# Will this change to a Trainium2 kernel pass its check?

The kernel runs 3 model parts in a row (glmedge, zamba, falcon3) on the 8 cores of one Trainium2 chip. It is written with Tile and Bass and kept as a source tree under src/, which a build step joins into one file. The check builds it, runs it in the instruction-level simulator with the race detector on, and compares the outputs with a reference. The source before the change passes.

## The change

~~~diff
--- a/src/common/exchange.py
+++ b/src/common/exchange.py
@@ -5,7 +5,7 @@
 SMALL = Place("small_x", 0)
 GROUP = [list(range(CORES))]
 LANES = 24
-LATENCY = 9000
+LATENCY = 7500
 def sums(view):
     return view[..., OWN:ROW].bitcast(F32)
 def words(view):
--- a/src/common/residual.py
+++ b/src/common/residual.py
@@ -2,20 +2,15 @@
 from src.common.exchange import sums
 from src.common.norms import sum_squares
 from src.common.transposes import turn
-from src.common.types import ALU, BF16, CORES, F32, OWN, P, TILES
+from src.common.types import ALU, BF16, CORES, OWN, P, TILES
 X1, ROUNDED, X2, X3 = Place("resid", 0, 1024, TILES), Place("resid", 3072, 512, TILES), Place("resid", 3072), Place("resid", 0)
 SENT, JUNK = Place("resid", 4608, 544, TILES), Place("resid", 6240)
-PARTIAL, TOTAL = Place("partial", 0, 4128, 2), Place("temp_a", 8192)
-def add_parts(k, parts, on_pe=True):
-    if on_pe:
-        bank = k.arena.single("parts")
-        for r in range(CORES):
-            k.nc.tensor.matmul(bank[:, :OWN], k.consts.ident[:], parts[:, r, :OWN], start=r == 0, stop=r == CORES - 1)
-        return bank[:, :OWN]
-    total = k.arena.tile(TOTAL, [P, OWN], F32, "total")
-    for r in range(1, CORES):
-        k.nc.gpsimd.tensor_tensor(total[:], total[:] if r > 1 else parts[:, 0, :OWN], parts[:, r, :OWN], ALU.add)
-    return total[:]
+PARTIAL = Place("partial", 0, 4128, 2)
+def add_parts(k, parts):
+    bank = k.arena.single("parts")
+    for r in range(CORES):
+        k.nc.tensor.matmul(bank[:, :OWN], k.consts.ident[:], parts[:, r, :OWN], start=r == 0, stop=r == CORES - 1)
+    return bank[:, :OWN]
 def send_turned(k, i, x, gain):
     nc = k.nc
     sent = k.arena.tile(SENT, [P, OWN + 2], BF16, "sent", i)
--- a/src/common/stream.py
+++ b/src/common/stream.py
@@ -3,7 +3,7 @@
 from src.common.arena import Place
 from src.common.types import BF16, P
 DEPTH, RUN = 16, 512
-SHORT = 3
+SHORT = 4
 RATE = 400.0
 BEHIND = mybir.DependencyInfo(mybir.DependencyClass.Sync, mybir.DependencyReason.DATA)
 class Stream:
@@ -12,7 +12,6 @@
         self.ring = [k.tc.alloc_semaphore(f"stream_{n}") for n in range(DEPTH)]
         self.short = [k.tc.alloc_semaphore(f"short_{n}") for n in range(SHORT)]
         self.mark = None
-        self.behind = None
     def load(self, tile, *pieces, run=RUN, ring=None):
         ring = ring or self.ring
         sem = ring[self.turn % len(ring)]
@@ -23,22 +22,22 @@
         return section
     def add(self, label, tile, *pieces, run=RUN):
         self.queue.append((label, tile, pieces, run))
-    def _next(self):
+    def _next(self, follow=None):
         _, tile, pieces, run = self.queue.popleft()
         section = self.load(tile, *pieces, run=run, ring=self.short)
-        for name in {self.mark, self.behind} - {None}:
-            self.k.tc.add_manual_dep(section, name, BEHIND, reason="the stream follows PE, and lets a send pass")
-        self.behind = None
+        if follow:
+            self.k.tc.add_manual_dep(section, follow, BEHIND, reason="the stream follows PE, or lets a send pass")
         return sum(dst.nbytes() for dst, _ in pieces)
     def flow(self):
         while True:
-            yield self._next() / self.rate if self.queue else 500
-    def release(self, count):
-        for _ in range(count):
-            self._next()
+            yield self._next(self.mark) / self.rate if self.queue else 500
+    def release(self, count=None, behind=None):
+        for _ in range(count or len(self.queue)):
+            self._next(behind)
+            behind = None
     def need(self, label):
         while any(one[0] == label for one in self.queue):
-            self._next()
+            self._next(self.mark)
 class Weight:
     VIEWS = {"tile": "(n p) c -> p n c", "run": "(p n) c -> p n c", "pair": "(r p j) c -> p r j c"}
     def __init__(self, k, place, name, rows, columns, each, order="tile"):
--- a/src/falcon3/keys.py
+++ b/src/falcon3/keys.py
@@ -12,7 +12,7 @@
 def turn_keys(k, f, half):
     f.keys[half] = k.arena.tile(KEYS_T[half], [P, BATCH // 2, 2, CACHE], BF16, f"keys_t{half}")
     raw = [load_pair(k, f, half, n) for n in range(PAIRS)]
-    yield 15000
+    yield 20000
     for n in range(PAIRS):
         yield 3000
         bank = k.arena.single("keys_bank", BF16)[:].rearrange("p (n f) -> p n f", n=8)
--- a/src/glmedge/attention.py
+++ b/src/glmedge/attention.py
@@ -14,20 +14,21 @@
     probs = k.arena.tile(PROBS, [P, HEADS, 384], BF16, "probs", i)
     softmax(k, probs[:, :, :seen], scores[:, :, :seen], g.stat(4 + i, 4), SCALE)
     return probs
-def attend(k, g, i, on_act=lambda: None):
+def attend(k, g, i, on_act=lambda: None, on_dve=lambda: None):
     nc = k.nc
     turned = rotate(k, g, i)
-    yield 700
+    yield 500
     q_t = to_dimensions(k, g, i, turned)
-    yield 900
+    yield 500
     probs = probabilities(k, g, i, q_t)
     on_act()
-    yield 2700
+    yield 2000
     bank = k.arena.single("probs_t", BF16)[:].rearrange("p (n f) -> p n f", n=8)
     turn(nc, k.consts, bank, [probs[:, h, s * P : s * P + P] for s in range(i + 1) for h in range(HEADS)])
     probs_t = k.arena.tile(PROBS_T, [P, 6, P], BF16, "probs_t", i)
     nc.vector.tensor_copy(probs_t[:, : 2 * i + 2, :], bank[:, : 2 * i + 2, :])
-    yield 700
+    on_dve()
+    yield 500
     mix = k.arena.single("mix")
     for s in range(i + 1):
         both = probs_t[:, 2 * s : 2 * s + 2, :].rearrange("p h f -> p (h f)")
--- a/src/glmedge/plan.py
+++ b/src/glmedge/plan.py
@@ -5,7 +5,7 @@
 from src.glmedge.config import HIDDEN, NAME, THIRD
 WQ, WK, WV = Place("qkv", 0), Place("qkv", 8192), Place("qkv", 12288)
 WO, GATE_UP, DOWN = Place("wo", 0), Place("gate_up", 0, 2048, 24), Place("down", 0)
-X, X_OWN = Place("down", 0, 4096, TILES), Place("zin", 32768)
+X, X_OWN = Place("down", 0, 4096, TILES), Place("temp_a", 7680)
 COS, SIN, GAIN, GAIN_RAW = (Place("const", at) for at in (3456, 3648, 3840, 3904))
 STATS, FACTORS = Place("temp_b", 14080, 32, 16), Place("const", 4064, 32, TILES)
 QK, TURNED_QK, BY_COS, BY_SIN = (Place("temp_b", at) for at in (0, 1536, 2304, 3072))
@@ -51,13 +51,13 @@
         self.gain = k.arena.tile(GAIN, [P, KT], F32, "gain")
         load(raw, (raw[:], w["g_a"].rearrange("(p n) -> p n", p=P)))
         k.nc.vector.tensor_copy(self.gain[:], raw[:])
+        for tile, name in ((self.cos, "cos"), (self.sin, "sin")):
+            load(tile, (tile[:], w[name].rearrange("(i p) c -> p i c", p=P)))
         first, second = zip(*(tuple(weight.loads(w[name])) for weight, name in ((self.wq, "w_q"), (self.wk, "w_k"), (self.wv, "w_v"))))
         for tile, piece in (*first, *second):
             load(tile, piece)
-        load(self.x[1], (self.x[1][:], w["x"][P : 2 * P, :]))
-        for tile, name in ((self.cos, "cos"), (self.sin, "sin")):
-            load(tile, (tile[:], w[name].rearrange("(i p) c -> p i c", p=P)))
-        load(self.x[2], (self.x[2][:], w["x"][2 * P :, :]))
+        for i in range(1, TILES):
+            load(self.x[i], (self.x[i][:], w["x"][i * P : i * P + P, :]))
     def load_vectors(self):
         self.k.vectors.pair("g_m", self.w["g_m"])
     def load_own(self):
--- a/src/schedule.py
+++ b/src/schedule.py
@@ -8,42 +8,44 @@
 from src.zamba import chain, finish as zamba_finish, inproj, out
 from src.zamba.plan import Zamba
 ENGINES = {getattr(mybir.EngineType, name) for name in ("PE", "Activation", "DVE", "Pool", "SP")}
-MLP = ((0, 0), (1, 0), (0, 1), (2, 0), (1, 1), (2, 1), (0, 2), (1, 2), 0, (2, 2), 1, 2)
+MLP = ((0, 0), (1, 0), (2, 0), (0, 1), (1, 1), (2, 1), (0, 2), (1, 2), 0, (2, 2), 1, 2)
 def loads(k, g, z, f):
     k.tables.use(LOG_EXP)
     g.load_first()
     g.load_rest()
-    k.stream.release(2)
+    k.stream.release(4)
     k.read_rank()
     k.read_early_rank()
     for layer in (g, z, f):
         layer.load_vectors()
     k.vectors.load("pair")
     g.load_own()
-def attention_part(k, g):
-    loom, attend = k.loom, []
-    def turn_x(i, first_on_dve):
+def attention_part(k, g, z):
+    loom, attend, due = k.loom, [], k.exchange.due
+    def turn_x(i, *on_dve):
         for half in range(2):
-            prologue.turn_x(k, g, i, half, on_dve=first_on_dve == (half == 0))
-    turn_x(0, True)
+            prologue.turn_x(k, g, i, half, on_dve[half])
+    turn_x(0, True, False)
     prologue.squares(k, g, 0)
-    for i in range(3):
-        loom.weave(qkv.project(k, g, i), *attend)
-        squares = (lambda n: lambda: prologue.squares(k, g, n))(i + 1) if i < 2 else lambda: None
-        attend.append(Side(attention.attend(k, g, i, squares)))
-        attend[i].pass_time(0)
-        if i < 2:
-            turn_x(i + 1, False)
-        if i == 0:
-            k.vectors.take_pairs()
-    loom.until(lambda: attend[1].done, *attend)
-    loom.weave(wo.attention_out(k, g, 0), attend[2])
+    loom.weave(qkv.project(k, g, 0))
+    attend.append(Side(attention.attend(k, g, 0, lambda: prologue.squares(k, g, 1), lambda: turn_x(2, True, True))))
+    attend[0].pass_time(0)
+    turn_x(1, False, True)
+    loom.weave(qkv.project(k, g, 1), *attend)
+    loom.until(lambda: attend[0].done, *attend)
+    k.stream.release(4, behind=k.exchange.last)
+    attend.append(Side(attention.attend(k, g, 1, lambda: prologue.squares(k, g, 2))))
+    loom.weave(qkv.project(k, g, 2), *attend)
+    attend.append(Side(attention.attend(k, g, 2)))
+    k.vectors.take_pairs()
+    loom.reach(due["a", 0], *attend)
+    loom.weave(wo.attention_out(k, g, 0), attend[1])
     wo.second_norm(k, g, 0)
-    k.stream.release(4)
-    loom.until(lambda: attend[2].done, attend[2])
+    z.load_weights()
+    k.stream.release(behind=k.exchange.last)
+    loom.until(lambda: attend[1].done and attend[2].done, *attend)
     loom.weave(wo.attention_out(k, g, 1))
     wo.second_norm(k, g, 1)
-    k.stream.release(4)
     def last_tile():
         yield k.exchange.left(("a", 2))
         yield from wo.attention_out(k, g, 2, side=True)
@@ -52,8 +54,6 @@
     return Side(last_tile())
 def mlp_part(k, g, z, f, last):
     loom = k.loom
-    loom.stream.wait = 0
-    z.load_weights()
     def constants():
         while not last.done:
             yield 500
@@ -73,8 +73,6 @@
             sides.append(turns[step])
         else:
             loom.until(lambda: turns[step, 2].done, *sides)
-            k.stream.need("down")
-            k.stream.rate = 190.0
             loom.weave(mlp.down(k, g, step), *sides)
             sides.append(Side(finished(k, g, z, step)))
     return sides
@@ -129,8 +127,8 @@
     g, z, f = Glmedge(k), Zamba(k), Falcon3(k)
     with k.tc.manual_schedule(engines=ENGINES):
         loads(k, g, z, f)
-        sides = mlp_part(k, g, z, f, attention_part(k, g))
+        sides = mlp_part(k, g, z, f, attention_part(k, g, z))
         f.load_weights()
-        k.stream.rate = 240.0
+        k.loom.stream.wait = 0
         zamba_part(k, g, z, f, sides)
 
~~~

## Review

The diff moves X_OWN in src/glmedge/plan.py from zin 32768 to temp_a 7680 and reorders the first loads. What do the places, load_first, load_rest and load_own look like in that file, and when is X_OWN filled?

~~~text
$ cat -n src/glmedge/plan.py | sed -n '1,75p'
1	from concourse import bass
2	from src.common.arena import Place
3	from src.common.stream import Weight
4	from src.common.types import BF16, F32, KT, OWN, P, TILES, WIDTH
5	from src.glmedge.config import HIDDEN, NAME, THIRD
6	WQ, WK, WV = Place("qkv", 0), Place("qkv", 8192), Place("qkv", 12288)
7	WO, GATE_UP, DOWN = Place("wo", 0), Place("gate_up", 0, 2048, 24), Place("down", 0)
8	X, X_OWN = Place("down", 0, 4096, TILES), Place("zin", 32768)
9	COS, SIN, GAIN, GAIN_RAW = (Place("const", at) for at in (3456, 3648, 3840, 3904))
10	STATS, FACTORS = Place("temp_b", 14080, 32, 16), Place("const", 4064, 32, TILES)
11	QK, TURNED_QK, BY_COS, BY_SIN = (Place("temp_b", at) for at in (0, 1536, 2304, 3072))
12	V, K_T, Q_T = Place("temp_b", 3840, 256, TILES), Place("temp_b", 4608), Place("temp_b", 5376, 512, 2)
13	PROBS, PROBS_T, MIXED = Place("temp_b", 6400, 1536, 2), Place("temp_b", 9472, 1536, 2), Place("temp_b", 12544, 512, TILES)
14	SILU, HID, HID_T = Place("temp_a", 0, 512, 2), Place("temp_a", 1024, 512, 4), Place("temp_a", 3072, 1536, TILES)
15	class GateUp:
16	    def __init__(self, k):
17	        self.k = k
18	        self.tiles = [k.arena.tile(GATE_UP, [P, 2, 2, THIRD], BF16, "gate_up", n) for n in range(3 * KT // 2)]
19	    def add(self, gate, up):
20	        for n, tile in enumerate(self.tiles):
21	            third, pair = n // (KT // 2), n % (KT // 2)
22	            columns = slice(third * THIRD, third * THIRD + THIRD)
23	            view = lambda source: source[pair * 2 * P : (pair + 1) * 2 * P, columns].rearrange("(p j) c -> p j c", j=2)
24	            self.k.stream.add("gate and up", tile, *((tile[:, :, s, :], view(source)) for s, source in enumerate((gate, up))))
25	    def __getitem__(self, at):
26	        third, n = at
27	        return self.tiles[third * KT // 2 + n // 2][:, n % 2].rearrange("p s c -> p (s c)")
28	    def tiles_of(self, third, first, last):
29	        return self.tiles[(third * KT + first) // 2 : (third * KT + last) // 2]
30	class Glmedge:
31	    def __init__(self, k):
32	        self.k, self.w = k, k.of(NAME)
33	        tile = k.arena.tile
34	        self.x = [tile(X, [P, WIDTH], BF16, "x", i) for i in range(TILES)]
35	        self.x_own = tile(X_OWN, [P, TILES, OWN], BF16, "x_own")
36	        self.wq, self.wk, self.wv = (Weight(k, at, name, WIDTH, n, 8, "run") for at, name, n in ((WQ, "wq", 256), (WK, "wk", P), (WV, "wv", P)))
37	        self.wo = Weight(k, WO, "wo", WIDTH, OWN, 8)
38	        self.gate_up = GateUp(k)
39	        self.down = Weight(k, DOWN, "down", HIDDEN, WIDTH, 1)
40	        self.cos, self.sin = tile(COS, [P, TILES, 32], BF16, "cos"), tile(SIN, [P, TILES, 32], BF16, "sin")
41	        self.k_t = tile(K_T, [P, TILES * P], BF16, "k_t")
42	        self.v, self.x1, self.factor, self.factor_m, self.qk, self.hid, self.hid_t = {}, {}, {}, {}, {}, {}, {}
43	        self.rounded, self.x2 = {}, {}
44	    def stat(self, n, width=1, place=STATS):
45	        return self.k.arena.tile(place, [P, width], F32, "stat", n)
46	    def load_first(self):
47	        k, w = self.k, self.w
48	        load = lambda *args: k.stream.load(*args, run=4096)
49	        load(self.x[0], (self.x[0][:], w["x"][:P, :]))
50	        raw = k.arena.tile(GAIN_RAW, [P, KT], BF16, "gain_raw")
51	        self.gain = k.arena.tile(GAIN, [P, KT], F32, "gain")
52	        load(raw, (raw[:], w["g_a"].rearrange("(p n) -> p n", p=P)))
53	        k.nc.vector.tensor_copy(self.gain[:], raw[:])
54	        first, second = zip(*(tuple(weight.loads(w[name])) for weight, name in ((self.wq, "w_q"), (self.wk, "w_k"), (self.wv, "w_v"))))
55	        for tile, piece in (*first, *second):
56	            load(tile, piece)
57	        load(self.x[1], (self.x[1][:], w["x"][P : 2 * P, :]))
58	        for tile, name in ((self.cos, "cos"), (self.sin, "sin")):
59	            load(tile, (tile[:], w[name].rearrange("(i p) c -> p i c", p=P)))
60	        load(self.x[2], (self.x[2][:], w["x"][2 * P :, :]))
61	    def load_vectors(self):
62	        self.k.vectors.pair("g_m", self.w["g_m"])
63	    def load_own(self):
64	        own = self.w["x"][:, bass.ds(self.k.early_rank * OWN, OWN)].rearrange("(i p) c -> p i c", p=P)
65	        self.k.nc.gpsimd.dma_start(self.x_own[:], own)
66	    def load_rest(self):
67	        k, w = self.k, self.w
68	        for tile, piece in self.wo.loads(w["w_o"]):
69	            k.stream.load(tile, piece)
70	        self.gate_up.add(w["w_gate"], w["w_up"])
71	        self.down.add("down", w["w_down"])
~~~

Line 65 fills x_own by a gpsimd DMA, and line 14 puts HID_T at temp_a 3072 with step 1536 over TILES, ending at 7680 if TILES is 3. Which tiles in src/ lie in temp_a, zin, resid or partial, and what are OWN, TILES and the arena sizes?

~~~text
$ grep -rnE 'temp_a|"zin"|"resid"|"partial"|"small|x_own|OWN,|OWN =|TILES =|^(P|CORES|WIDTH|KT|BATCH)\b.*=' src
src/common/arena.py:8:    "zin": 37120,
src/common/arena.py:11:    "small_x": 1024,
src/common/arena.py:13:    "resid": 6784,
src/common/arena.py:14:    "partial": 2 * 4128,
src/common/arena.py:15:    "temp_a": 9216,
src/common/root.py:5:from src.common.types import CORES, OWN, P
src/common/exchange.py:2:from src.common.types import BF16, CORES, F32, OWN, P, TILES, U16
src/common/exchange.py:5:SMALL = Place("small_x", 0)
src/common/exchange.py:19:        self.small = arena.tile(SMALL, [P, CORES, 64], BF16, "small_x")
src/common/types.py:6:P = 128
src/common/types.py:8:TILES = 3
src/common/types.py:9:WIDTH = 2048
src/common/types.py:10:CORES = 8
src/common/types.py:11:OWN = WIDTH // CORES
src/common/types.py:12:KT = WIDTH // P
src/common/residual.py:5:from src.common.types import ALU, BF16, CORES, F32, OWN, P, TILES
src/common/residual.py:6:X1, ROUNDED, X2, X3 = Place("resid", 0, 1024, TILES), Place("resid", 3072, 512, TILES), Place("resid", 3072), Place("resid", 0)
src/common/residual.py:7:SENT, JUNK = Place("resid", 4608, 544, TILES), Place("resid", 6240)
src/common/residual.py:8:PARTIAL, TOTAL = Place("partial", 0, 4128, 2), Place("temp_a", 8192)
src/zamba/plan.py:6:WZ, WVAL, WBC, WDT, WO = Place("zin", 0), Place("zin", 16384), Place("zin", 32768), Place("zin", 36864), Place("qkv", 0)
src/zamba/finish.py:4:from src.common.types import ALU, BF16, OWN, P, TILES
src/zamba/out.py:5:from src.common.types import ALU, BF16, CORES, OWN, P
src/glmedge/mlp.py:6:from src.common.types import ACT, ALU, BF16, CORES, KT, OWN, P, WIDTH
src/glmedge/mlp.py:47:    partial = k.arena.tile(PARTIAL, [P, CORES, OWN + 2], BF16, "partial", i)
src/glmedge/plan.py:4:from src.common.types import BF16, F32, KT, OWN, P, TILES, WIDTH
src/glmedge/plan.py:7:WO, GATE_UP, DOWN = Place("wo", 0), Place("gate_up", 0, 2048, 24), Place("down", 0)
src/glmedge/plan.py:8:X, X_OWN = Place("down", 0, 4096, TILES), Place("zin", 32768)
src/glmedge/plan.py:14:SILU, HID, HID_T = Place("temp_a", 0, 512, 2), Place("temp_a", 1024, 512, 4), Place("temp_a", 3072, 1536, TILES)
src/glmedge/plan.py:35:        self.x_own = tile(X_OWN, [P, TILES, OWN], BF16, "x_own")
src/glmedge/plan.py:37:        self.wo = Weight(k, WO, "wo", WIDTH, OWN, 8)
src/glmedge/plan.py:39:        self.down = Weight(k, DOWN, "down", HIDDEN, WIDTH, 1)
src/glmedge/plan.py:64:        own = self.w["x"][:, bass.ds(self.k.early_rank * OWN, OWN)].rearrange("(i p) c -> p i c", p=P)
src/glmedge/plan.py:65:        self.k.nc.gpsimd.dma_start(self.x_own[:], own)
src/glmedge/finish.py:2:from src.common.types import ALU, BF16, OWN, P, TILES
src/glmedge/wo.py:2:from src.common.types import ALU, BF16, F32, KT, OWN, P
src/glmedge/wo.py:12:    nc.vector.tensor_tensor(rounded[:], bank[:, :OWN], g.x_own[:, i, :], ALU.add)
src/glmedge/wo.py:15:    nc.vector.tensor_tensor(g.x1[i][:], bank[:, :OWN], g.x_own[:, i, :], ALU.add)
src/falcon3/config.py:3:BATCH, HEADS, HEAD, CACHE = 16, 2, 256, 256
src/falcon3/plan.py:8:KEYS = Place("temp_b", 0, 2048, 4), Place("temp_a", 0, 2048, 4)
src/falcon3/plan.py:9:BY_COS, BY_SIN, TURNED, V_NEW, PART = (Place("temp_a", at) for at in (0, 1024, 2048, 2560, 0))
(44 lines in all)
~~~

X_OWN now spans temp_a 7680 to 9216 (3 x 256 x 2 bytes) and ends exactly at the 9216 arena size; HID_T ends at 7680, and WBC starts at the zin 32768 that X_OWN left. The new order now calls z.load_weights earlier. How does the zamba plan place and load its weights?

~~~text
$ cat -n src/zamba/plan.py | sed -n '1,80p'
1	from concourse import bass
2	from src.common.arena import Place
3	from src.common.stream import Weight
4	from src.common.types import ALU, BF16, F32, KT, P, TILES, TOKENS, WIDTH
5	from src.zamba.config import ALL_CHANNELS, CHANNELS, GROUPS, HEADS, NAME, STATE, TAPS
6	WZ, WVAL, WBC, WDT, WO = Place("zin", 0), Place("zin", 16384), Place("zin", 32768), Place("zin", 36864), Place("qkv", 0)
7	SKIP, FACTORS = Place("const", 3936), Place("const", 4064, 32, TILES)
8	U, INTER, TAPS_D, SKIP_D = (Place("temp_b", at) for at in (0, 3872, 14592, 19712))
9	VAL_T, GATED = Place("temp_b", 4896), Place("temp_b", 4896)
10	PUT, GET = Place("temp_b", 5920, 256, TILES), Place("temp_b", 6688)
11	VAL_DT, MIX_T, DECAYED = Place("temp_b", 6944), Place("temp_b", 6944), Place("temp_b", 7968, 1024, 2)
12	STEPS, FADE, CROSS = Place("temp_b", 10016), Place("temp_b", 10016), Place("temp_b", 12064)
13	FACTOR_ROW, DIAGONAL, DECAYS = Place("temp_b", 12832, 512, 2), Place("temp_b", 13856), Place("temp_b", 14368)
14	SILU_Z, SMALL, STATS = Place("temp_b", 20736, 1024, 2), Place("temp_b", 22784, 32, 5), Place("temp_b", 14464, 32, 4)
15	TILES_U = CHANNELS // P + 1
16	class Zamba:
17	    def __init__(self, k):
18	        self.k, self.w = k, k.of(NAME)
19	        self.factor, self.row, self.u_bank, self.steps, self.silu_z = ({} for _ in range(5))
20	        self.x, self.e, self.dt, self.log, self.fade, self.decays = ({} for _ in range(6))
21	        self.put, self.get, self.cross, self.val_t, self.decayed, self.gated, self.mix_t, self.x3 = ({} for _ in range(8))
22	        self.sent = 0
23	    def small(self, n, name, dtype=F32):
24	        return self.k.arena.tile(SMALL, [P, HEADS], dtype, name, n)
25	    def stat(self, n):
26	        return self.k.arena.tile(STATS, [P, 1], F32, "zstat", n)
27	    def end_factor(self, i):
28	        return self.k.arena.tile(FACTORS, [P, 1], F32, "end_factor", i)
29	    def parts(self, rank):
30	        group = rank // 2 * STATE
31	        starts = (rank * CHANNELS, ALL_CHANNELS + group, ALL_CHANNELS + GROUPS * STATE + group)
32	        return [bass.ds(start, width) for start, width in zip(starts, (CHANNELS, STATE, STATE))]
33	    def load_vectors(self):
34	        w, v = self.w, self.k.vectors
35	        v.pair("g_a_zamba", w["g_a"])
36	        v.column("g_o", w["g_o"].rearrange("(n c) -> n c", c=P))
37	        def rows(view):
38	            values, put, get = (w["taps"][:, columns] for columns in self.parts(self.k.early_rank))
39	            for m in range(TILES_U - 1):
40	                yield view[TAPS * m : TAPS * m + TAPS, :], values[:, m * P : m * P + P]
41	            yield view[TAPS * m + TAPS :, :STATE], put
42	            yield view[TAPS * m + TAPS :, STATE:], get
43	        v.columns("taps", TAPS * TILES_U, rows)
44	        for name in ("dt_bias", "a_log", "skip"):
45	            v.spread(name, w[name][:])
46	    def make_constants(self):
47	        k, nc, v = self.k, self.k.nc, self.k.vectors
48	        self.bias, self.rate = v.on_all("dt_bias"), v.on_all("a_log")
49	        k.tables.exp(self.rate, self.rate)
50	        nc.vector.tensor_scalar_mul(self.rate, self.rate, -1.0)
51	        skip = k.arena.tile(SKIP, [P, CHANNELS // P], F32, "skip")
52	        for half in range(2):
53	            rows = slice(half * STATE, half * STATE + STATE)
54	            nc.vector.tensor_copy(skip[rows, :], v.on_all("skip")[rows, half::2])
55	        self.skip_d = self._diagonals(SKIP_D, skip[:], "skip_d")
56	        self.taps_d = self._diagonals(TAPS_D, v["taps"], "taps_d")
57	    def start(self):
58	        self.u = self.k.arena.tile(U, [P, TILES_U, TAPS - 1 + TOKENS], BF16, "u")
59	        self.k.nc.vector.memset(self.u[:, :, : TAPS - 1], 0.0)
60	    def _diagonals(self, place, columns, name):
61	        n = columns.shape[1]
62	        out = self.k.arena.tile(place, [P, n, P], BF16, name)
63	        ident = self.k.consts.ident[:].unsqueeze(1).to_broadcast([P, n, P])
64	        self.k.nc.gpsimd.tensor_tensor(out[:], ident, columns.unsqueeze(2).to_broadcast([P, n, P]), ALU.mult)
65	        return out
66	    def load_weights(self):
67	        k, w, add = self.k, self.w, self.k.stream.add
68	        self.wz, self.wval = (Weight(k, at, name, WIDTH, CHANNELS, 2, "pair") for at, name in ((WZ, "wz"), (WVAL, "wval")))
69	        self.wdt = k.arena.tile(WDT, [P, KT, HEADS], BF16, "wdt")
70	        self.wbc = k.arena.tile(WBC, [P, KT, 2 * STATE], BF16, "wbc")
71	        values, put, get = (w["w_u"][:, columns] for columns in self.parts(k.rank))
72	        rows, tiles = "(r p j) c -> p r j c", "p (r j) c -> p r j c"
73	        both = ((put, slice(0, STATE)), (get, slice(STATE, 2 * STATE)))
74	        by_j = lambda t, order, j: t.rearrange(order, j=2, **({"p": P} if order == rows else {}))[:, :, j]
75	        add("states", self.wdt, *((by_j(self.wdt[:], tiles, j), by_j(w["w_dt"], rows, j)) for j in range(2)))
76	        add("states", self.wbc, *((by_j(self.wbc[:, :, at], tiles, j), by_j(source, rows, j)) for source, at in both for j in range(2)))
77	        for tile, (dst, src) in self.wval.loads(values):
78	            add("values", tile, *((dst[:, :, j], src[:, :, j]) for j in range(2)))
79	        self.wz.add("gate", w["w_z"])
80	        self.wo = Weight(k, WO, "zwo", CHANNELS, WIDTH, 1)
~~~

Separately from the Zamba plan, the diff keeps calls of attention_part, mlp_part and zamba_part in one issue order. What is the whole old src/schedule.py around those parts, and where do the Side objects and loads stand?

~~~text
$ cat -n src/schedule.py | sed -n '1,80p'
1	from concourse import mybir
2	from src.common.tables import LOG_EXP
3	from src.common.weave import Side
4	from src.falcon3 import chain as falcon3_chain, keys, rope as falcon3_rope
5	from src.falcon3.plan import Falcon3
6	from src.glmedge import attention, finish as glmedge_finish, mlp, prologue, qkv, wo
7	from src.glmedge.plan import Glmedge
8	from src.zamba import chain, finish as zamba_finish, inproj, out
9	from src.zamba.plan import Zamba
10	ENGINES = {getattr(mybir.EngineType, name) for name in ("PE", "Activation", "DVE", "Pool", "SP")}
11	MLP = ((0, 0), (1, 0), (0, 1), (2, 0), (1, 1), (2, 1), (0, 2), (1, 2), 0, (2, 2), 1, 2)
12	def loads(k, g, z, f):
13	    k.tables.use(LOG_EXP)
14	    g.load_first()
15	    g.load_rest()
16	    k.stream.release(2)
17	    k.read_rank()
18	    k.read_early_rank()
19	    for layer in (g, z, f):
20	        layer.load_vectors()
21	    k.vectors.load("pair")
22	    g.load_own()
23	def attention_part(k, g):
24	    loom, attend = k.loom, []
25	    def turn_x(i, first_on_dve):
26	        for half in range(2):
27	            prologue.turn_x(k, g, i, half, on_dve=first_on_dve == (half == 0))
28	    turn_x(0, True)
29	    prologue.squares(k, g, 0)
30	    for i in range(3):
31	        loom.weave(qkv.project(k, g, i), *attend)
32	        squares = (lambda n: lambda: prologue.squares(k, g, n))(i + 1) if i < 2 else lambda: None
33	        attend.append(Side(attention.attend(k, g, i, squares)))
34	        attend[i].pass_time(0)
35	        if i < 2:
36	            turn_x(i + 1, False)
37	        if i == 0:
38	            k.vectors.take_pairs()
39	    loom.until(lambda: attend[1].done, *attend)
40	    loom.weave(wo.attention_out(k, g, 0), attend[2])
41	    wo.second_norm(k, g, 0)
42	    k.stream.release(4)
43	    loom.until(lambda: attend[2].done, attend[2])
44	    loom.weave(wo.attention_out(k, g, 1))
45	    wo.second_norm(k, g, 1)
46	    k.stream.release(4)
47	    def last_tile():
48	        yield k.exchange.left(("a", 2))
49	        yield from wo.attention_out(k, g, 2, side=True)
50	        yield 900
51	        wo.second_norm(k, g, 2)
52	    return Side(last_tile())
53	def mlp_part(k, g, z, f, last):
54	    loom = k.loom
55	    loom.stream.wait = 0
56	    z.load_weights()
57	    def constants():
58	        while not last.done:
59	            yield 500
60	        k.vectors.load("column", "row")
61	        yield 12000
62	        k.vectors.turn()
63	        z.make_constants()
64	        f.make_constants()
65	    def turned(i, third):
66	        yield 1500
67	        mlp.turn_hidden(k, g, i, third)
68	    sides, turns = [last, Side(constants()), Side(keys.turn_keys(k, f, 0), 40000)], {}
69	    for step in MLP:
70	        if isinstance(step, tuple):
71	            loom.weave(mlp.gate_up(k, g, *step), *sides)
72	            turns[step] = Side(turned(*step))
73	            sides.append(turns[step])
74	        else:
75	            loom.until(lambda: turns[step, 2].done, *sides)
76	            k.stream.need("down")
77	            k.stream.rate = 190.0
78	            loom.weave(mlp.down(k, g, step), *sides)
79	            sides.append(Side(finished(k, g, z, step)))
80	    return sides
~~~

Lines 66 to 80 allocate wz, wval, wdt, wbc and zamba wo when load_weights is called; schedule.py line 56 called it after attention_part. How does src/common/arena.py order two tiles that share bytes, and does allocation or first write take the slot?

~~~text
$ cat -n src/common/arena.py | sed -n '1,75p'
1	from typing import NamedTuple
2	from src.common.types import F32, P
3	REGIONS = {
4	    "gate_up": 49152,
5	    "down": 24576,
6	    "qkv": 16384,
7	    "wo": 8192,
8	    "zin": 37120,
9	    "ring_a": 3 * 4128,
10	    "ring_b": 3 * 4128,
11	    "small_x": 1024,
12	    "const": 4288,
13	    "resid": 6784,
14	    "partial": 2 * 4128,
15	    "temp_a": 9216,
16	    "temp_b": 23072,
17	}
18	BANK = 2048
19	class Place(NamedTuple):
20	    region: str
21	    offset: int
22	    size: int = 0
23	    copies: int = 1
24	    def at(self, i):
25	        return START[self.region] + self.offset + (i % self.copies) * self.size
26	def starts():
27	    at, out = 0, {}
28	    for name, size in REGIONS.items():
29	        assert size % 32 == 0, name
30	        out[name] = at
31	        at += size
32	    return out
33	START = starts()
34	class Arena:
35	    MAIN, SIDE, SINGLE = (0, 1, 2, 3), (4,), (6, 7)
36	    def __init__(self, tc, stack):
37	        self.sbuf = stack.enter_context(tc.sbuf_pool(name="arena", bufs=1))
38	        self.psum = stack.enter_context(tc.psum_pool(name="banks", bufs=1))
39	        self.turn = {self.MAIN: 0, self.SIDE: 0, self.SINGLE: 0}
40	    def tile(self, place, shape, dtype, name, i=0):
41	        width = 4 if dtype == F32 else 2
42	        for n in shape[1:]:
43	            width *= n
44	        end = place.offset + (place.size * place.copies if place.size else width)
45	        assert end <= REGIONS[place.region] and (not place.size or width <= place.size), (name, end, width)
46	        return self.sbuf.tile(list(shape), dtype, name=f"{name}_{i}", offset=place.at(i))
47	    def _banks(self, name, slots, size, dtype):
48	        self.turn[slots] += 1
49	        at = slots[(self.turn[slots] - 1) % len(slots)] * BANK
50	        return self.psum.tile([P, size // (4 if dtype == F32 else 2)], dtype, name=name, offset=at)
51	    def main(self, n, name, dtype=F32):
52	        return self.psum.tile([P, BANK // (4 if dtype == F32 else 2)], dtype, name=name, offset=n * BANK)
53	    def next_main(self, name):
54	        return self._banks(name, self.MAIN, BANK, F32)
55	    def wide(self, name):
56	        return self._banks(name, self.SIDE, 2 * BANK, F32)
57	    def single(self, name, dtype=F32):
58	        return self._banks(name, self.SINGLE, BANK, dtype)
~~~

The arena question stands beside a second one from the diff: the short ring grows from 3 to 4 semaphores and _next changes its dependence. How does the old src/common/stream.py load, wait and issue, and what does Weight do when it is made?

~~~text
$ cat -n src/common/stream.py | sed -n '1,70p'
1	from collections import deque
2	from concourse import mybir
3	from src.common.arena import Place
4	from src.common.types import BF16, P
5	DEPTH, RUN = 16, 512
6	SHORT = 3
7	RATE = 400.0
8	BEHIND = mybir.DependencyInfo(mybir.DependencyClass.Sync, mybir.DependencyReason.DATA)
9	class Stream:
10	    def __init__(self, k):
11	        self.k, self.turn, self.queue, self.rate = k, 0, deque(), RATE
12	        self.ring = [k.tc.alloc_semaphore(f"stream_{n}") for n in range(DEPTH)]
13	        self.short = [k.tc.alloc_semaphore(f"short_{n}") for n in range(SHORT)]
14	        self.mark = None
15	        self.behind = None
16	    def load(self, tile, *pieces, run=RUN, ring=None):
17	        ring = ring or self.ring
18	        sem = ring[self.turn % len(ring)]
19	        self.turn += 1
20	        with self.k.tc.tile_critical(name=f"load_{self.turn}", done={(sem, 16 * len(pieces)): [tile]}) as section:
21	            for dst, src in pieces:
22	                self.k.nc.sync.dma_start(dst, src, max_dma_last_dim=run).then_inc(sem, 16)
23	        return section
24	    def add(self, label, tile, *pieces, run=RUN):
25	        self.queue.append((label, tile, pieces, run))
26	    def _next(self):
27	        _, tile, pieces, run = self.queue.popleft()
28	        section = self.load(tile, *pieces, run=run, ring=self.short)
29	        for name in {self.mark, self.behind} - {None}:
30	            self.k.tc.add_manual_dep(section, name, BEHIND, reason="the stream follows PE, and lets a send pass")
31	        self.behind = None
32	        return sum(dst.nbytes() for dst, _ in pieces)
33	    def flow(self):
34	        while True:
35	            yield self._next() / self.rate if self.queue else 500
36	    def release(self, count):
37	        for _ in range(count):
38	            self._next()
39	    def need(self, label):
40	        while any(one[0] == label for one in self.queue):
41	            self._next()
42	class Weight:
43	    VIEWS = {"tile": "(n p) c -> p n c", "run": "(p n) c -> p n c", "pair": "(r p j) c -> p r j c"}
44	    def __init__(self, k, place, name, rows, columns, each, order="tile"):
45	        self.k, self.each, self.order, self.tiles = k, each, order, []
46	        for first in range(0, rows // P, each):
47	            at = Place(place.region, place.offset + first * columns * 2)
48	            self.tiles.append(k.arena.tile(at, [P, each, columns], BF16, f"{name}_{first}"))
49	    def loads(self, source):
50	        pairs = self.order == "pair"
51	        view = source.rearrange(self.VIEWS[self.order], p=P, **({"j": 2} if pairs else {}))
52	        step = self.each // 2 if pairs else self.each
53	        for i, tile in enumerate(self.tiles):
54	            to = tile[:].rearrange("p (r j) c -> p r j c", j=2) if pairs else tile[:]
55	            yield tile, (to, view[:, i * step : i * step + step])
56	    def add(self, label, source):
57	        for tile, piece in self.loads(source):
58	            self.k.stream.add(label, tile, piece)
59	    def __getitem__(self, at):
60	        n, columns = at if isinstance(at, tuple) else (at, slice(None))
61	        return self.tiles[n // self.each][:, n % self.each, columns]
62	    def tiles_of(self, first, last):
63	        return self.tiles[first // self.each : -(-last // self.each)]
64	def in_turn(*each):
65	    for loads in zip(*each):
66	        yield from loads
~~~

Also from the diff: LATENCY changes, and release now follows k.exchange.last, while loom.reach is given due["a", 0] from k.exchange.due. What do due, last and left mean in src/common/exchange.py, and do they exist before the first attend has sent?

~~~text
$ cat -n src/common/exchange.py | sed -n '1,80p'
1	from src.common.arena import Place
2	from src.common.types import BF16, CORES, F32, OWN, P, TILES, U16
3	ROW = OWN + 2
4	RING_A, RING_B = Place("ring_a", 0, 4128, 3), Place("ring_b", 0, 4128, 3)
5	SMALL = Place("small_x", 0)
6	GROUP = [list(range(CORES))]
7	LANES = 24
8	LATENCY = 9000
9	def sums(view):
10	    return view[..., OWN:ROW].bitcast(F32)
11	def words(view):
12	    return view.bitcast(U16)
13	class Exchange:
14	    def __init__(self, tc, arena, stack, loom):
15	        nc = tc.nc
16	        self.used, self.loom, self.due, self.last = 0, loom, {}, None
17	        self.a = [arena.tile(RING_A, [P, CORES, ROW], BF16, "ring_a", i) for i in range(TILES)]
18	        self.b = [arena.tile(RING_B, [P, CORES, ROW], BF16, "ring_b", i) for i in range(TILES)]
19	        self.small = arena.tile(SMALL, [P, CORES, 64], BF16, "small_x")
20	        self.staged = [nc.dram_tensor(f"staged_{i}", [P, CORES, tiles, OWN], BF16) for i, tiles in enumerate((TILES, TILES - 1))]
21	        self.staged_last = nc.dram_tensor("staged_last", [16, CORES, 2 * OWN], BF16)
22	        into = [t[:] for t in (*self.a, *self.b, self.small, *self.staged, self.staged_last)]
23	        self.cc = stack.enter_context(tc.collective(replica_groups=GROUP, shared_outs=into, sems=LANES))
24	    def lane(self):
25	        self.used += 1
26	        return self.cc.sems[self.used - 1]
27	    def left(self, key):
28	        return max(0, self.due[key] - self.loom.clock)
29	    def _send(self, key, dst, src, **how):
30	        self.due[key] = self.loom.clock + LATENCY
31	        lane = self.lane()
32	        inc = self.cc.remote_dma_broadcast_einops(words(dst), words(src), remote_sem=lane, **how)
33	        self.cc.wait_inc(lane, inc, acquire=[dst])
34	        self.last = self.cc.last_trigger.ins.name
35	    def gather(self, key, dst, src):
36	        self._send(key, dst, src, repeat="R p f -> S p R f")
37	    def scatter(self, key, dst, src):
38	        self._send(key, dst, src, rearrange="R p S f -> S p R f")
39	    def operand(self, i, n):
40	        return self.b[i][:, n // 2, n % 2 * P : n % 2 * P + P]
~~~

exchange.py lines 30 and 34 set due and last when a send is issued, and the new x_own overlaps the bytes of TOTAL that the diff deletes. Who calls add_parts, who sets mark, behind or the loom's clock and reach, who issues on sync, and which sides allocate single banks?

~~~text
$ grep -rnE 'add_parts|\.mark|\.behind|def reach|\.reach\(|nc\.sync|\.single\(|pass_time|stream\.(load|need|release|rate|wait|flow)|on_dve|take_pairs|\.last\b|tile_critical' src
src/schedule.py:16:    k.stream.release(2)
src/schedule.py:25:    def turn_x(i, first_on_dve):
src/schedule.py:27:            prologue.turn_x(k, g, i, half, on_dve=first_on_dve == (half == 0))
src/schedule.py:34:        attend[i].pass_time(0)
src/schedule.py:38:            k.vectors.take_pairs()
src/schedule.py:42:    k.stream.release(4)
src/schedule.py:46:    k.stream.release(4)
src/schedule.py:55:    loom.stream.wait = 0
src/schedule.py:76:            k.stream.need("down")
src/schedule.py:77:            k.stream.rate = 190.0
src/schedule.py:106:        k.stream.need("values")
src/schedule.py:112:            k.stream.need("out")
src/schedule.py:120:        k.stream.need("gate")
src/schedule.py:134:        k.stream.rate = 240.0
src/common/stream.py:14:        self.mark = None
src/common/stream.py:15:        self.behind = None
src/common/stream.py:20:        with self.k.tc.tile_critical(name=f"load_{self.turn}", done={(sem, 16 * len(pieces)): [tile]}) as section:
src/common/stream.py:22:                self.k.nc.sync.dma_start(dst, src, max_dma_last_dim=run).then_inc(sem, 16)
src/common/stream.py:29:        for name in {self.mark, self.behind} - {None}:
src/common/stream.py:31:        self.behind = None
src/common/weave.py:5:    def pass_time(self, ns):
src/common/weave.py:20:    def _pass_time(self, ns, sides):
src/common/weave.py:23:            side.pass_time(ns)
src/common/weave.py:27:            self._pass_time(ns, sides)
src/common/weave.py:28:            self.stream.pass_time(ns)
src/common/weave.py:31:            self._pass_time(250, sides)
src/common/weave.py:32:    def reach(self, time, *sides):
src/common/root.py:36:                    self.k.nc.sync.dma_start(out, arrived)
src/common/vectors.py:34:    def take_pairs(self):
src/common/vectors.py:38:        bank = k.arena.single("vectors_t", BF16)[:].rearrange("p (n f) -> p n f", n=8)
src/common/vectors.py:42:        bank = k.arena.single("spread")
src/common/exchange.py:16:        self.used, self.loom, self.due, self.last = 0, loom, {}, None
src/common/exchange.py:34:        self.last = self.cc.last_trigger.ins.name
src/common/pipeline.py:8:        with self.k.tc.tile_critical(name=f"pipe_{self.turn}", done=done) as section:
src/common/pipeline.py:15:        self.k.stream.mark = section.name
src/common/pipeline.py:24:    def copy_out(self, on_dve, out, bank, finished):
src/common/pipeline.py:25:        (self.dve if on_dve else self.act)(lambda: (self.nc.vector.tensor_copy if on_dve else self.nc.scalar.copy)(out, bank))
src/common/pipeline.py:26:        return {(self.by_dve if on_dve else self.by_act, 1): finished}
src/common/residual.py:9:def add_parts(k, parts, on_pe=True):
src/common/residual.py:11:        bank = k.arena.single("parts")
(81 lines in all)
~~~

The names weave, until and reach in the diff decide when a side is emitted, which the removal of pass_time(0) for the second and third attend changes. How does src/common/weave.py advance sides and the stream?

~~~text
$ cat -n src/common/weave.py | sed -n '1,75p'
1	COLUMNS_PER_NS = 1.5
2	class Side:
3	    def __init__(self, steps, wait=0):
4	        self.steps, self.wait, self.done = steps, wait, False
5	    def pass_time(self, ns):
6	        self.wait -= ns
7	        while not self.done and self.wait <= 0:
8	            wait = next(self.steps, None)
9	            self.done, self.wait = wait is None, wait or 0
10	    def drain(self):
11	        for _ in self.steps:
12	            pass
13	        self.done = True
14	def drain(*sides):
15	    for side in sides:
16	        side.drain()
17	class Loom:
18	    def __init__(self):
19	        self.clock, self.stream = 0, None
20	    def _pass_time(self, ns, sides):
21	        self.clock += ns
22	        for side in sides:
23	            side.pass_time(ns)
24	    def weave(self, main, *sides):
25	        for columns in main:
26	            ns = columns / COLUMNS_PER_NS
27	            self._pass_time(ns, sides)
28	            self.stream.pass_time(ns)
29	    def until(self, ready, *sides):
30	        while not ready():
31	            self._pass_time(250, sides)
32	    def reach(self, time, *sides):
33	        self.until(lambda: self.clock >= time, *sides)
~~~

weave lines 25 to 28 emit one step of project before any side; attend 1 no longer has pass_time(0) before project 2, and the QK place has no second copy. Does src/glmedge/qkv.py allocate qk, v or k_t before its first yield, and which bank does it hold?

~~~text
$ cat -n src/glmedge/qkv.py | sed -n '1,60p'
1	from src.common.types import ACT, BF16, F32, KT, P
2	from src.glmedge.plan import QK, V
3	from src.glmedge.prologue import factor
4	def project(k, g, i):
5	    nc = k.nc
6	    bank = k.arena.main(2 * (i % 2), "qkv")
7	    for half in range(2):
8	        for at, w in ((slice(0, 256), g.wq), (slice(256, 384), g.wk), (slice(384, 512), g.wv)):
9	            for n in range(8 * half, 8 * half + 8):
10	                first, last = n == 0 and at.start == 0, n == KT - 1 and at.stop == 512
11	                x = k.exchange.operand(i, n)
12	                k.stream.mark = nc.tensor.matmul(bank[:, at], x, w[n], start=first, stop=last, skip_group_check=True).ins.name
13	                yield at.stop - at.start
14	    factor(k, g, i)
15	    g.qk[i] = k.arena.tile(QK, [P, 384], F32, "qk", i)
16	    nc.scalar.activation(g.qk[i][:], bank[:, :384], ACT.Copy, scale=g.factor[i][:])
17	    g.v[i] = k.arena.tile(V, [P, P], BF16, "v", i)
18	    nc.scalar.activation(g.v[i][:], bank[:, 384:512], ACT.Copy, scale=g.factor[i][:])
~~~

qkv.py yields before line 15 allocates qk, so attend 1 can rotate qk 1 first. MLP now puts (2, 0) third, after two gate_up runs. How does src/glmedge/wo.py read x_own, and what times do attention_out with side=True and second_norm need before tile 2 is ready?

~~~text
$ cat -n src/glmedge/wo.py | sed -n '1,60p'
1	from src.common.residual import ROUNDED, X1, send_turned
2	from src.common.types import ALU, BF16, F32, KT, OWN, P
3	def attention_out(k, g, i, side=False):
4	    nc = k.nc
5	    bank = k.arena.wide("wo") if side else k.arena.main(2 - 2 * i, "wo")
6	    for n in range(KT):
7	        mixed = k.exchange.a[i][:, n // 2, n % 2 * P : n % 2 * P + P]
8	        k.stream.mark = nc.tensor.matmul(bank[:, :OWN], mixed, g.wo[n], start=n == 0, stop=n == KT - 1).ins.name
9	        if not side:
10	            yield OWN
11	    rounded = k.arena.tile(ROUNDED, [P, OWN], BF16, "x1_bf16", i)
12	    nc.vector.tensor_tensor(rounded[:], bank[:, :OWN], g.x_own[:, i, :], ALU.add)
13	    g.rounded[i] = rounded
14	    g.x1[i] = k.arena.tile(X1, [P, OWN], F32, "x1", i)
15	    nc.vector.tensor_tensor(g.x1[i][:], bank[:, :OWN], g.x_own[:, i, :], ALU.add)
16	def second_norm(k, g, i):
17	    send_turned(k, i, g.rounded[i], k.vectors.own("g_m"))
~~~

wo.py lines 6 to 15 yield nothing with side=True and read x_own at lines 12 and 15. Which calls still pass on_pe or use TOTAL, where is the hid tile indexed, and does keys.py load its KEYS pairs through the stream or another queue?

~~~text
$ grep -rnE 'add_parts\(|on_pe|TOTAL|def turn_x|tile\(HID|tile\(KEYS|tile\(PROBS|def load_pair|dma_start\(|tile\(PARTIAL|\.arena\.wide|loom\.stream|Side\(k?\.?stream|scalar\.dma|last_trigger|x_own|\.operand\(' src
src/schedule.py:25:    def turn_x(i, first_on_dve):
src/schedule.py:55:    loom.stream.wait = 0
src/common/stream.py:22:                self.k.nc.sync.dma_start(dst, src, max_dma_last_dim=run).then_inc(sem, 16)
src/common/root.py:36:                    self.k.nc.sync.dma_start(out, arrived)
src/common/vectors.py:33:                self.k.nc.gpsimd.dma_start(dst, src)
src/common/exchange.py:34:        self.last = self.cc.last_trigger.ins.name
src/common/residual.py:8:PARTIAL, TOTAL = Place("partial", 0, 4128, 2), Place("temp_a", 8192)
src/common/residual.py:9:def add_parts(k, parts, on_pe=True):
src/common/residual.py:10:    if on_pe:
src/common/residual.py:15:    total = k.arena.tile(TOTAL, [P, OWN], F32, "total")
src/common/kernel.py:21:        self.loom.stream = Side(self.stream.flow(), 1e9)
src/zamba/mix.py:16:    both = k.arena.wide("mix")
src/zamba/inproj.py:33:        k.stream.mark = nc.tensor.matmul(z.steps[i], k.exchange.operand(i, n), z.wdt[:, n, :], start=n == 0, stop=n == KT - 1).ins.name
src/zamba/inproj.py:36:        k.stream.mark = nc.tensor.matmul(bank[:, :P], z.wbc[:, n, :], k.exchange.operand(i, n), start=n == 0, stop=n == KT - 1).ins.name
src/zamba/inproj.py:45:            k.stream.mark = k.nc.tensor.matmul(to, w, k.exchange.operand(i, n), start=n == 0, stop=n == KT - 1).ins.name
src/zamba/inproj.py:56:        products = [(bank[:, :CHANNELS], k.exchange.operand(i, n), z.wz[n], n == 0, n == KT - 1) for n in range(first, first + EACH)]
src/zamba/decay.py:22:    bank = k.arena.wide("exponents")
src/zamba/finish.py:12:    total = add_parts(k, k.exchange.a[i][:])
src/zamba/out.py:14:    partial = z.partial = k.arena.tile(PARTIAL, [P, CORES, OWN + 2], BF16, "zpartial", i)
src/glmedge/prologue.py:6:def turn_x(k, g, i, half, on_dve):
src/glmedge/prologue.py:20:    junk = k.arena.tile(PARTIAL, [P, WIDTH], BF16, "squares", i)
src/glmedge/mlp.py:20:    hid = g.hid[i, third] = k.arena.tile(HID, [P, THIRD], BF16, "hid", turns)
src/glmedge/mlp.py:29:            (bank[:], k.exchange.operand(i, n), g.gate_up[third, n], n == 0, n == KT - 1) for n in range(first, first + EACH)
src/glmedge/mlp.py:40:        g.hid_t[i] = k.arena.tile(HID_T, [P, BLOCKS, P], BF16, "hid_t", i)
src/glmedge/mlp.py:47:    partial = k.arena.tile(PARTIAL, [P, CORES, OWN + 2], BF16, "partial", i)
src/glmedge/plan.py:35:        self.x_own = tile(X_OWN, [P, TILES, OWN], BF16, "x_own")
src/glmedge/plan.py:65:        self.k.nc.gpsimd.dma_start(self.x_own[:], own)
src/glmedge/finish.py:5:    total = add_parts(k, k.exchange.a[i][:])
src/glmedge/attention.py:10:    scores = k.arena.wide("scores")[:].rearrange("p (h s) -> p h s", h=HEADS)
src/glmedge/attention.py:14:    probs = k.arena.tile(PROBS, [P, HEADS, 384], BF16, "probs", i)
src/glmedge/attention.py:28:    probs_t = k.arena.tile(PROBS_T, [P, 6, P], BF16, "probs_t", i)
src/glmedge/wo.py:5:    bank = k.arena.wide("wo") if side else k.arena.main(2 - 2 * i, "wo")
src/glmedge/wo.py:12:    nc.vector.tensor_tensor(rounded[:], bank[:, :OWN], g.x_own[:, i, :], ALU.add)
src/glmedge/wo.py:15:    nc.vector.tensor_tensor(g.x1[i][:], bank[:, :OWN], g.x_own[:, i, :], ALU.add)
src/glmedge/qkv.py:11:                x = k.exchange.operand(i, n)
src/falcon3/mix.py:10:    probs_t = f.tile(PROBS_T, [P, 2, P], BF16, "fprobs_t_sb")
src/falcon3/scores.py:24:    stats, own = f.tile(STATS, [P, 4], F32, "fstats"), f.tile(PROBS, [P, BATCH], F32, "own_new")
src/falcon3/scores.py:27:    probs = f.tile(PROBS, [P, 1, CACHE + 1], BF16, "fprobs")
src/falcon3/keys.py:6:def load_pair(k, f, half, n):
src/falcon3/keys.py:7:    raw = k.arena.tile(KEYS[half], [P, 2, 2 * HEAD], BF16, f"keys{half}", n)
(41 lines in all)
~~~

The grep shows add_parts called at glmedge/finish.py line 5 and zamba/finish.py line 12, both without on_pe, and TOTAL used only in residual.py. The hid tile is indexed by turns at mlp.py line 20; the queue behind load_pair was not shown. Does the changed kernel pass the check?

## Verdict

1. The change moves X_OWN to temp_a 7680, calls z.load_weights before tiles 1 and 2 leave attention, releases all that is queued in the stream by then, reorders attention and MLP, and drops TOTAL.
2. Memory: wbc starts at zin 32768, the old x_own place, while wo.py lines 12 and 15 still have to read x_own. The move removes that clash. x_own takes 3 x 256 x 2 = 1536 bytes, 7680 to 9216, the size of temp_a; HID_T ends at 3072 + 3 x 1536 = 7680. TOTAL overlapped, but both add_parts callers use PE.
3. Down over x: the full release follows project 2, so turn_x(2) and squares 2 are issued before it.
4. QK: qkv.py yields before line 15, and weave line 27 runs the attend 1 side first, so qk 1 is rotated before qk 2 takes its place.
5. MLP order: (2, 0) needs the last tile's norm. At most 7500 minus wo 1 (16 x 256 / 1.5 = 2731) leaves 4769, plus 900. Two gate_up runs likely last about 10900, so the norm is issued in time; gate_up's yields were not read in full.
6. Sends: attend 0 is done before exchange.last and due are used, so both likely exist.
7. Open: reuse of four short semaphores by a long release. The old ring of three already met a release of four; the library guard was not read. Likely ordered. The zin clash weighs most and is closed.

Forecast: passes.

## The check

~~~text
tile_stack_glmedge_zamba_falcon3.py: 48 modules, 1581 lines
Relative error of output 0 in the simulator: 4.297e-03
Relative error of output 1 in the simulator: 6.472e-03
Relative error of output 2 in the simulator: 7.220e-03
1 passed
~~~

## What the pass rests on

The run printed one pass and both outcomes agree; it did not show why. The safety likely rests on X_OWN leaving zin. Where in lib/concourse/tile.py does Tile decide when a tile at an occupied offset may start, and what does it do if the old tile is still to be read?

~~~text
$ grep -rnE 'waiting for tile slot|manual_schedule|[Rr]elease.*(tile|slot)|overlap' lib/concourse/tile.py
(library or docs, not printed)
~~~

That grep led to tile.py line 2735, which names pending pool allocations and releases, but gave no rule for a tile still to be read. Which lines of lib/concourse describe when a tile's allocation is placed in the order and when it is released?

~~~text
$ grep -rnE 'pending_pool|tile slot|manual_schedule|tile_release|release_tile|pool_alloc|released (when|at|after|before)' lib/concourse
(library or docs, not printed)
~~~

The grep pointed to tile_rust.pyi line 667 for manual_schedule and gave no release rule. What do the pages in docs/ say about tiles that share an offset, allocation order and access after the place is taken?

~~~text
$ grep -rnE 'offset=|[Ss]ame (bytes|slot|offset|address)|tile slot|manual_schedule|releas(e|ed) .*(tile|slot|last)' docs
(library or docs, not printed)
~~~

The page 02-tile.md says at line 48 that offset tiles may overlap and that the first write of a tile waits for the last use of those written earlier on its bytes. What happens there to a late read of the earlier tile, once the later one has its first write?

~~~text
$ cat -n docs/trainium-docs/programming-models/02-tile.md | sed -n '46,66p'
(library or docs, not printed)
~~~

By line 48 a tile's first write is held back until earlier-written tiles that share its bytes have been used for the last time. The MLP order looks more binding: what does gate_up in src/glmedge/mlp.py need from second_norm of tile 2?

~~~text
$ cat -n src/glmedge/mlp.py | sed -n '8,50p'
8	from src.glmedge.plan import FACTORS, HID, HID_T, SILU
9	BLOCKS = HIDDEN // P
10	EACH = 4
11	def factor(k, g, i):
12	    g.factor_m[i] = g.stat(i, place=FACTORS)
13	    rstd_of_parts(k, g.factor_m[i][:], sums(k.exchange.b[i][:]), WIDTH, EPS)
14	def gate_up(k, g, i, third):
15	    nc, pipe, turns = k.nc, k.pipe, len(g.hid)
16	    if third == 0:
17	        factor(k, g, i)
18	    bank = k.arena.next_main("gate_up")
19	    silu = k.arena.tile(SILU, [P, THIRD], BF16, "silu", turns)
20	    hid = g.hid[i, third] = k.arena.tile(HID, [P, THIRD], BF16, "hid", turns)
21	    gate, up = bank[:, :THIRD], bank[:, THIRD:]
22	    def evacuate():
23	        factor = g.factor_m[i]
24	        pipe.act(lambda: nc.scalar.activation(silu[:], gate, ACT.Silu, scale=factor[:]))
25	        pipe.dve(lambda: nc.vector.scalar_tensor_tensor(hid[:], up, factor[:], silu[:], ALU.mult, ALU.mult), after_act=1)
26	        return {(pipe.by_act, 1): [], (pipe.by_dve, 1): [factor, bank, silu, hid]}
27	    for first in range(0, KT, EACH):
28	        products = [
29	            (bank[:], k.exchange.operand(i, n), g.gate_up[third, n], n == 0, n == KT - 1) for n in range(first, first + EACH)
30	        ]
31	        used = [k.exchange.b[i], *g.gate_up.tiles_of(third, first, first + EACH)]
32	        if first + EACH < KT:
33	            pipe.piece(products, used + [bank])
34	        else:
35	            k.tables.use(SILU_SET)
36	            pipe.piece(products, used, evacuate)
37	        yield 2 * THIRD * EACH
38	def turn_hidden(k, g, i, third):
39	    if third == 0:
40	        g.hid_t[i] = k.arena.tile(HID_T, [P, BLOCKS, P], BF16, "hid_t", i)
41	    bank = k.arena.single("hid_t", BF16)[:].rearrange("p (n f) -> p n f", n=8)
42	    turn(k.nc, k.consts, bank, [g.hid[i, third][:, :P], g.hid[i, third][:, P:]])
43	    copy = k.nc.scalar.copy if third % 2 else k.nc.vector.tensor_copy
44	    copy(g.hid_t[i][:, 2 * third : 2 * third + 2, :], bank[:, :2, :])
45	def down(k, g, i):
46	    pipe, hid_t = k.pipe, g.hid_t[i]
47	    partial = k.arena.tile(PARTIAL, [P, CORES, OWN + 2], BF16, "partial", i)
48	    for c in range(4):
49	        bank = k.arena.next_main("down")
50	        out = partial[:, 2 * c : 2 * c + 2, :OWN]
~~~

mlp.py lines 16, 17 and 11 to 13 read the sums of exchange.b[2] as soon as (2, 0) is entered, and no line there waits for the last side. Does the check fail when the two gate_up runs ahead of (2, 0) are taken away?

The place of (2, 0) in MLP guards tile 2's received rows. The last side issues attention_out and second_norm for tile 2 only as the loom's clock passes, while mlp.gate_up(2, 0) reads the sums and rows of exchange.b[2] with no guard of its own. Two gate_up runs stand ahead in the changed order. With (2, 0) first, its reads are issued before the send that gives b[2] its sums and acquires it, so factor likely reads bytes that no send has yet written.

~~~diff
--- a/src/schedule.py
+++ b/src/schedule.py
@@ -8,7 +8,7 @@
 from src.zamba import chain, finish as zamba_finish, inproj, out
 from src.zamba.plan import Zamba
 ENGINES = {getattr(mybir.EngineType, name) for name in ("PE", "Activation", "DVE", "Pool", "SP")}
-MLP = ((0, 0), (1, 0), (2, 0), (0, 1), (1, 1), (2, 1), (0, 2), (1, 2), 0, (2, 2), 1, 2)
+MLP = ((2, 0), (0, 0), (1, 0), (0, 1), (1, 1), (2, 1), (0, 2), (1, 2), 0, (2, 2), 1, 2)
 def loads(k, g, z, f):
     k.tables.use(LOG_EXP)
     g.load_first()
~~~

The build likely accepts it and the simulator stops with a bad read: factor for tile 2 reads uninitialized sums of ring_b 2. A data race against the incoming rows is the next likely outcome.

~~~text
tile_stack_glmedge_zamba_falcon3.py: 48 modules, 1581 lines
E   concourse.bass_interp.WorkerFailure: Worker process crashed during simulation: 3 (exit code 1), 5 (exit code 1), 6 (exit code 1), 7 (exit code 1), 8 (exit code 1)
E   Worker 3 raised RuntimeError: Attempt to read data for sbuf tensor ring_b_2_124 (id: 17) accessed memory that's uninitialized [len(self.mem_ids) = 315]
E   caused by RuntimeError: in instruction I-954: OpDebugInfo(OpDebugInfoData { op_name: None, tensorizer_id: None, filename: Some("tile_stack_glmedge_zamba_falcon3.py"), lineno: Some(790), bass_funcname: Some("common_norms__rstd_of_parts"), kernel_name: Some("test_tile_stack_glmedge_zamba_falcon3:timed_kernel"), 
E   (The other workers' errors are in this exception's `raised`, and on stderr.)
1 failed
~~~

## Why

In src/schedule.py the changed MLP puts (2, 0) after (0, 0) and (1, 0). The last side issues attention_out and second_norm for tile 2, which calls send_turned, as the loom's clock passes. mlp.gate_up(2, 0) calls factor, which reads the sums of exchange.b[2], and no line there checks that the side is done. With (2, 0) first, factor is issued before weave advances any side, and worker 3 (core 2) stopped in rstd_of_parts on uninitialized bytes of ring_b_2. That run bears out this order alone; none isolates the move of X_OWN, the four short semaphores or the full release.

In these runs the first gate_up of tile 2 held when issued after the first gate_up of tiles 0 and 1, and failed when issued ahead of both.

Read before the verdict: src/glmedge/plan.py:1-75, src/zamba/plan.py:1-80, src/schedule.py:1-80, src/common/arena.py:1-75, src/common/stream.py:1-70, src/common/exchange.py:1-80, src/common/weave.py:1-75, src/glmedge/qkv.py:1-60, src/glmedge/wo.py:1-60.
